# Will this change to a Trainium2 kernel pass its check?

The kernel runs 3 model parts in a row (opt, t5dec, granited) on the 8 cores of one Trainium2 chip. It is written with Tile and Bass and kept as a source tree under src/, which a build step joins into one file. The check builds it, runs it in the instruction-level simulator with the race detector on, and compares the outputs with a reference. The source before the change passes.

## The change

~~~diff
--- a/src/main.py
+++ b/src/main.py
@@ -25,7 +25,7 @@
         t, g = Layer(k, "t5dec", outs[1], broadcasts=True), Layer(k, "granited", outs[2])
         s = opt.setup(k, outs[0], next_rows=t["x"])
         k.stream.give(t, t5dec_plan.units(t))
-        rest = lambda: k.stream.take(t, "rest")
+        rest = lambda arrived: k.stream.take(t, "rest", after=[arrived])
         opt.run(s, t, t5dec_plan.FIRST.values(), later=lambda: self_attention.prepare(t), at_end=rest)
         rows = g["x_nat"][0:BATCH, :]
         with k.exchange.block(t, t5dec_plan.BLOCK, [g["x_nat"]]):
--- a/src/opt/stages.py
+++ b/src/opt/stages.py
@@ -69,6 +69,6 @@
         w.prefetch(behind, sizes, [*s.users["down", 0], *s.users["qkvo", 1]], WINDOWS["next", 1])
         s.plan.add("later", "POOL", 2.0, s.users["up", 1], later, rank=-90)
         s.plan.trace(s.tc)
-        at_end()
+        at_end(s.plan.named(f"d2a.{LAYERS - 1}.{CHUNKS - 1}.1").traced)
         store(s, x)
 
--- a/src/t5dec/plan.py
+++ b/src/t5dec/plan.py
@@ -21,9 +21,8 @@
     "g_c_row": need([1, C], BF16, "self", "units"),
     "g_m_row": need([1, C], BF16, "self", "units"),
     "x": need([P, D], BF16, "opt.attn0", "self"),
-    "mask": need([P, 2, P], BF16, LATER, "self"),
+    **needs(LATER, "self", {"mask": ([P, 2, P],), "g_a": ([P, KT], F32)}),
     **needs("self", "self", {
-        "g_a": ([P, KT], F32),
         **{f"{name}": ([P, 1], F32) for name in ("ssq1", "rs1", "scale1")}, "rsb1": ([P, T], F32),
         "qsT": ([P, 2, T],), "ksT": ([P, 2, T],), "vs": ([P, C],),
         "ss_bias": ([P, HL], F32), "ss_sum": ([P, HL], F32), "ss_p": ([P, HL, P],), "ss_pT": ([P, HL, T],),
--- a/src/t5dec/self_attention.py
+++ b/src/t5dec/self_attention.py
@@ -10,6 +10,7 @@
 from src.t5dec.memory import gains
 def prepare(st):
     st.const.make("identf", "ones", "onesf", "neghalf", "eps6")
+    gains(st, "g_a", "o (p k) -> o k p", 6)
     mask = st.tile("mask")
     for n in range(2):
         causal(st.nc, mask[:, n, :], MASKED)
@@ -18,7 +19,6 @@
     evacuate(st.nc, "DVE", st.tile("xs")[:], st["x"][:, mine])
 def self_attention(st):
     st.warm(WARM_START, 3)
-    gains(st, "g_a", "o (p k) -> o k p", 5)
     square_sums(st.nc, flat(st["kT"]), st["x"][:], st.tile("ssq1")[:])
     x_transposed(st)
     st.warm(WARM_X, 3)
~~~

## Review

The change moves the gains call that fills g_a into prepare, widens the tile's life to LATER, and passes an instruction to the rest take. Lines 28 and 29 of src/main.py show rest as a closure given to opt.run as at_end, and prepare given as later. How does src/opt/stages.py call both?

~~~text
$ cat -n src/opt/stages.py | sed -n '1,80p'
1	from src.common import gathers
2	from src.common.scheduler import Plan
3	from src.common.types import CORES, P
4	from src.opt.attention import attention, out_proj
5	from src.opt.config import CHUNKS, LANES, LAYERS, LOAD_SLACK, PAIRS, SLOW_LOADS, WINDOWS
6	from src.opt.layer import Opt
7	from src.opt.mlp import down, up
8	from src.opt.plan import BANKS, BLOCK, ROTATING
9	from src.opt.prompt import prompt
10	from src.opt.qkv import qkv
11	from src.opt.ranks import rank_of
12	from src.opt.setup import load_vectors, setup_consts
13	from src.opt.sums import combine, out_name
14	from src.opt.traffic import Traffic, key_of
15	from src.opt.weights import Weights
16	def store(s, x):
17	    rows = lambda c: s.out[c * P : (c + 1) * P, :]
18	    others, todo = range(1, CORES), [(c, n) for c in range(1, CHUNKS) for n in range(2)]
19	    by_rank = lambda c, n, r: s.h[c][:].rearrange("p s q i f -> p (s q) i f")[:, r, n]
20	    arrivals = [(key_of(out_name(c, n)), others, 1, [by_rank(c, n, r) for r in others]) for c, n in todo]
21	    def put(i):
22	        if i == 0:
23	            s.nc.sync.dma_start(out=rows(0), in_=s.next_rows[:])
24	        c, n = todo[i]
25	        dst = rows(c).rearrange("t (b q i f) -> t i q b f", b=2, q=PAIRS, i=2)[:, n]
26	        src = s.h[c][:].rearrange("p s (q b) i f -> p (s q) b i f", b=2)[:, :, :, n]
27	        for side in range(2):
28	            s.nc.sync.dma_start(out=dst[:, :, side], in_=src[:, :, side])
29	    gathers.at_rank0(x, arrivals, put)
30	def add_layers(s, w, traffic):
31	    h_ready, prev = prompt(s)
32	    for key in "qkvo":
33	        w.load(key, 0)
34	    for layer in range(LAYERS):
35	        if layer:
36	            start, end = WINDOWS["qkvo", 1]
37	            for n, key in enumerate("qkvo"):
38	                window = [start + (end - start) * k / 4 for k in (n, n + 1)]
39	                w.load(key, layer, after=s.users["prompt"], window=window)
40	        done = [qkv(s, w, layer, c, h_ready[c]) for c in range(CHUNKS)]
41	        if layer == 0:
42	            for op in s.late_loads:
43	                op.hold = s.plan.named("K.0.0.0")
44	                op.deps.append(op.hold)
45	        if layer:
46	            w.load("up", layer, after=s.users["qkvo", 0], window=WINDOWS["up", 1])
47	        else:
48	            w.load("up", 0, window=WINDOWS["up", 0])
49	        mixed = [attention(s, layer, c, done, traffic) for c in range(CHUNKS)]
50	        post = [out_proj(s, w, layer, c, mixed[c], prev[c], traffic) for c in range(CHUNKS)]
51	        hids = [up(s, w, layer, c, post[c][0], traffic) for c in range(CHUNKS)]
52	        w.load("down", layer, after=s.users["up", 0] if layer else s.users["prompt"], window=WINDOWS["down", layer])
53	        parts = [down(s, w, layer, c, hids[c], post[c][1], traffic) for c in range(CHUNKS)]
54	        sums = [combine(s, layer, c, *parts[c], traffic) for c in range(CHUNKS)]
55	        h_ready, prev = [gathered for gathered, _ in sums], [biased for _, biased in sums]
56	def setup(k, out, next_rows):
57	    slots = ROTATING | {name: banks for name, (_, banks) in BANKS.items()} | {"s": 1, "lane": LANES, "slow": SLOW_LOADS}
58	    s = Opt(k, out, Plan(slots, rank_of, SLOW_LOADS, LOAD_SLACK), next_rows)
59	    k.stream.depth = LANES
60	    for stats in s.stats:
61	        s.nc.gpsimd.memset(stats[:], 0.0)
62	    return s
63	def run(s, behind, sizes, later, at_end):
64	    with s.exchange.block(s, BLOCK, [s.next_rows]) as x:
65	        w = Weights(s)
66	        setup_consts(s)
67	        load_vectors(s)
68	        add_layers(s, w, Traffic(s.plan, x))
69	        w.prefetch(behind, sizes, [*s.users["down", 0], *s.users["qkvo", 1]], WINDOWS["next", 1])
70	        s.plan.add("later", "POOL", 2.0, s.users["up", 1], later, rank=-90)
71	        s.plan.trace(s.tc)
72	        at_end()
73	        store(s, x)
~~~

In src/opt/stages.py line 70 adds prepare as a planned POOL op and line 72 calls at_end after trace, before store. What does named mean in src/common/scheduler.py, and in what order are ops placed?

~~~text
$ cat -n src/common/scheduler.py | sed -n '1,80p'
1	from src.common.order import behind
2	class Op:
3	    def __init__(self, name, eng, dur, deps, emit, lat, acquire, release, rank):
4	        self.name, self.eng, self.dur, self.emit = name, eng, dur, emit
5	        self.deps, self.lat = deps, lat
6	        self.acquire, self.release, self.rank = acquire, release, rank
7	        self.tail = 0.0
8	        self.start = self.end = self.traced = None
9	        self.hold = None
10	        self.alone = False
11	class Plan:
12	    HOPS = {("PE", "PE"): 0.2, ("PE", "*"): 0.15, ("*", "PE"): 0.12, ("*", "POOL"): 0.15}
13	    def __init__(self, slots, rank_of, slow_loads, slack):
14	        self.ops, self.rank_of, self.slow_loads, self.slack = [], rank_of, slow_loads, slack
15	        self.slots = {pool: [0.0] * n for pool, n in slots.items()}
16	        self.taken = dict.fromkeys(slots, 0)
17	    def add(self, name, eng, dur, deps=(), emit=None, lat=0.0, acquire=(), release=(), rank=0.0):
18	        rank += self.rank_of(name)
19	        op = Op(name, eng, dur, [d for d in deps if d is not None], emit, lat, acquire, release, rank)
20	        self.ops.append(op)
21	        return op
22	    def named(self, name):
23	        return next(op for op in self.ops if op.name == name)
24	    def _hop(self, a, b):
25	        if a.eng == b.eng:
26	            return 0.0 if a.eng == "PE" else 0.04
27	        for key in ((a.eng, b.eng), (a.eng, "*"), ("*", b.eng)):
28	            if key in self.HOPS:
29	                return self.HOPS[key]
30	        return 0.08
31	    def _tails(self):
32	        for op in reversed(self.ops):
33	            op.tail += op.dur + op.lat
34	            for dep in op.deps:
35	                dep.tail = max(dep.tail, op.tail + self._hop(dep, op))
36	    def order(self, window=0.03):
37	        self._tails()
38	        users = {op: [] for op in self.ops}
39	        missing = {}
40	        for op in self.ops:
41	            missing[op] = len(op.deps)
42	            for dep in op.deps:
43	                users[dep].append(op)
44	        free, held = {}, {}
45	        ready = {op: 0.0 for op in self.ops if not missing[op]}
46	        placed = []
47	        def slot_time(op):
48	            slots = [(self.slots[a], self.taken[a]) for a in op.acquire]
49	            return max((times[n % len(times)] for times, n in slots), default=0.0)
50	        while ready:
51	            best = {}
52	            for op, at in ready.items():
53	                start = max(at, free.get(op.eng, 0.0), slot_time(op))
54	                best.setdefault(op.eng, []).append((start, op))
55	            pick = None
56	            for cands in best.values():
57	                first = min(s for s, _ in cands)
58	                if first == float("inf"):
59	                    continue
60	                start, op = max(((s, o) for s, o in cands if s <= first + window), key=lambda c: c[1].tail + c[1].rank)
61	                if pick is None or start < pick[0]:
62	                    pick = (start, op)
63	            assert pick is not None, "the plan waits for a slot that nothing frees"
64	            start, op = pick
65	            op.start, op.end = start, start + op.dur
66	            free[op.eng] = op.end
67	            del ready[op]
68	            placed.append(op)
69	            for a in op.acquire:
70	                k = self.taken[a] % len(self.slots[a])
71	                self.taken[a] += 1
72	                self.slots[a][k] = float("inf")
73	                held[op, a] = k
74	            for taker, a in op.release:
75	                self.slots[a][held[taker, a]] = op.end + op.lat + 0.1
76	            for user in users[op]:
77	                missing[user] -= 1
78	                if not missing[user]:
79	                    ready[user] = max(d.end + d.lat + self._hop(d, user) for d in user.deps)
80	        assert len(placed) == len(self.ops), "the plan has a cycle"
~~~

The diff moves the gains call in src/t5dec/self_attention.py from self_attention to prepare and changes its last argument from 5 to 6. That file imports gains from src/t5dec/memory.py. What does gains do with its last argument?

~~~text
$ cat -n src/t5dec/memory.py | sed -n '1,60p'
1	import itertools
2	from src.common.evacuate import evacuate, evacuate_split
3	from src.common.gathers import pair, paired
4	from src.common.matmul import column, turn
5	from src.common.types import BF16, F32, KT, P
6	from src.t5dec.config import C, OWN_TILES
7	def gains(st, name, pattern, bank):
8	    out = st.tile(name)
9	    n = out.shape[1]
10	    ps, cols = st.bank(bank, out.shape, F32, f"{name}_ps"), st[f"{name}_row"][:].rearrange(pattern, k=n)
11	    for k in range(n):
12	        column(st.nc, ps[:, k : k + 1], cols[:, k, :], st.const["ones"][0:1, :], k == 0, k == n - 1)
13	    evacuate(st.nc, "DVE", out[:], ps[:])
14	def own_x_columns(st):
15	    ps = st.bank(5, [P, 2, P], BF16, "xsps")
16	    cols = st["xs"][:].rearrange("t (q m) -> t m q", m=2)
17	    turn(st.nc, ps, (cols[:, m, :] for m in range(2)), st.const["ident"][:])
18	    evacuate(st.nc, "DVE", st.tile("xsT")[:], ps[:])
19	def transpose_mem(st, n):
20	    memT = st.tile(f"memT{n}")
21	    slots = st[f"mem{n}"][:].rearrange("r (d k) -> r k d", k=KT)
22	    for part in range(2):
23	        ks = range(8 * part, 8 * part + 8)
24	        ps = st.bank(6 + part, [P, 8, P], BF16, "mps")
25	        turn(st.nc, ps, (slots[:, k, :] for k in ks), st.const["ident"][:])
26	        evacuate_split(st.nc, memT[:, ks.start : ks.stop, :], ps, 5)
27	def share_tiles(st):
28	    for n in range(OWN_TILES):
29	        pair(st.exchange, f"mem{n}", st[f"memT{OWN_TILES + n}"][:], st[f"memT{n}"][:], "shared", apart=True)
30	    for n in range(OWN_TILES):
31	        paired(st.exchange, f"mem{n}", st[f"memT{OWN_TILES + n}"][:])
32	def k_unit(st, j):
33	    ps = st.bank(next(st.unit_banks), [P, 2, P], F32, f"kps{j}")
34	    steps = [(ct, k) for part in range(2) for ct in range(2) for k in range(8 * part, 8 * part + 8)]
35	    for n, (ct, k) in enumerate(steps):
36	        w = st["wck"][:, k, P * ct : P * ct + P]
37	        st.mm(ps[:, ct, :], w, st[f"memT{j}"][:, k, :], start=n == 0, stop=n == len(steps) - 1)
38	    evacuate(st.nc, "ACT", st["kT"][:, :, P * j : P * j + P], ps[:])
39	def v_unit(st, j, parts=(0, 1), bank=None, engine="ACT"):
40	    if 0 in parts:
41	        st.open_values = st.bank(next(st.unit_banks) if bank is None else bank, [P, C], F32, f"vps{j}")
42	    ps = st.open_values
43	    ks = range(0 if 0 in parts else KT // 2, KT if 1 in parts else KT // 2)
44	    pairs = [(st[f"memT{j}"][:, k, :], st["wcv"][:, k, :]) for k in ks]
45	    st.accumulate(ps[:], pairs, start=0 in parts, stop=1 in parts)
46	    if 1 in parts:
47	        evacuate(st.nc, engine, st["v"][:, j, :], ps[:])
48	def start_units(st):
49	    st.unit_banks = itertools.cycle((1, 0))
50	def memory_units(st, order):
51	    for unit in order.split():
52	        kind, j = unit[0], int(unit[1])
53	        if kind in "vw":
54	            v_unit(st, j, ("vw".index(kind),), 0, "DVE")
55	        elif kind == "*":
56	            st.warm(j, 0)
57	        elif kind == "X":
58	            own_x_columns(st)
59	        elif kind == "G":
60	            gains(st, "g_c", "o (q k) -> o k q", 5)
~~~

gains reads the g_a_row tile through a bank that st.bank gives and copies on DVE. Is g_a_row in FIRST of src/t5dec/plan.py, loaded by the prefetch, or in the rest unit?

~~~text
$ cat -n src/t5dec/plan.py | sed -n '79,135p'
79	def _ffn(st, n, desc):
80	    part = lambda src: runs(st.ins[src], KT)[:, 4 * n : 4 * n + 4, :]
81	    return fill(st, f"wg{n}", part("w_gate"), desc=desc) + fill(st, f"wu{n}", part("w_up"), desc=desc)
82	def _down(st, parts):
83	    src = runs(st.ins["w_down"], KF)
84	    return [load for n in parts for load in fill(st, f"wd{n}", src[:, 5 * n : 5 * n + 5, :], desc=DESC_FREE)]
85	FIRST = {"wq": 8192, "wk": 8192, "wv": 8192, "mem0": 4096, "mem1": 4096}
86	def units(st):
87	    row, square, mem = (lambda name, of=of: of(st, name) for of in (_row, _square, _mem))
88	    out = {"wq": lambda: row("g_a") + square("wq"), "wk": lambda: square("wk"), "wv": lambda: square("wv")}
89	    out |= {"mem0": lambda: mem(0), "mem1": lambda: mem(1)}
90	    out["rest"] = lambda: (
91	        square("wck") + mem(2) + row("g_c") + row("g_m") + square("wcv") + mem(3) + square("wo") + square("wcq")
92	    )
93	    out["ffn, first half"] = lambda: _ffn(st, 0, DESC_BUSY) + _ffn(st, 1, DESC_BUSY) + square("wco")
94	    out["ffn, second half"] = lambda: _ffn(st, 2, DESC_FREE) + _ffn(st, 3, DESC_FREE) + _down(st, DOWN_AHEAD)
95	    out["down"] = lambda: _down(st, DOWN_BEHIND)
96	    return out
~~~

The listing of src/common/scheduler.py stops at line 80, before trace is shown. How does trace call emit, and what does traced hold for an op?

~~~text
$ cat -n src/common/scheduler.py | sed -n '80,140p'
80	        assert len(placed) == len(self.ops), "the plan has a cycle"
81	        return placed
82	    def trace(self, tc):
83	        gemms, slow, sends = [], [], []
84	        for op in self.order():
85	            if op.emit is not None:
86	                op.traced = op.emit()
87	            if op.eng == "PE" and op.traced is not None:
88	                gemms.append(op)
89	            if op.hold is not None:
90	                behind(tc, op.traced, op.hold.traced, "leave the DMA engines to others")
91	            if op.alone:
92	                sends.append(op)
93	            if op.acquire == ("slow",):
94	                held = [g for g in gemms[-30:] if g.end <= op.start - self.slack][-1:]
95	                held += sends[-1:] + slow[-self.slow_loads :][: len(slow) >= self.slow_loads]
96	                for before in held:
97	                    behind(tc, op.traced, before.traced, "pace the loads")
98	                slow.append(op)
~~~

src/t5dec/plan.py line 88 puts g_a_row in unit wq, which is in FIRST; src/common/scheduler.py lines 84 to 86 call emits in planned order. Which banks do opt tiles hold in src/opt/plan.py, bank 6 above all?

~~~text
$ cat -n src/opt/plan.py | sed -n '1,80p'
1	from typing import NamedTuple
2	from src.common.arena import need, needs
3	from src.common.exchange import Block
4	from src.common.types import BF16, CORES, D, F32, KT, OWN, P
5	from src.opt.config import CHUNKS, HID, HT, LAYERS, LOCAL, PAIRS, T
6	STAGES = ("attn0", "mlp0", "attn1", "up1", "down1")
7	BANKS = {"acc": (0, 5), "s": (5, 2), "t": (7, 1)}
8	ROTATING = {"sm": 3, "p": 4, "pt": 2, "yp": 2}
9	class Matrix(NamedTuple):
10	    at: int
11	    tiles: int
12	    cols: int
13	    per_load: int
14	    first: str
15	    last: str
16	MATRICES = {
17	    ("q", 0): Matrix(0, KT, OWN, 8, "attn0", "attn0"),
18	    ("k", 0): Matrix(8, KT, OWN, 8, "attn0", "attn0"),
19	    ("v", 0): Matrix(16, KT, OWN, 8, "attn0", "attn0"),
20	    ("o", 0): Matrix(24, 4, D // 2, 2, "attn0", "attn0"),
21	    ("up", 0): Matrix(32, KT, HID, 1, "attn0", "mlp0"),
22	    ("down", 0): Matrix(64, KT, D // 2, 1, "mlp0", "mlp0"),
23	    ("q", 1): Matrix(96, KT, OWN, 4, "mlp0", "attn1"),
24	    ("k", 1): Matrix(104, KT, OWN, 4, "mlp0", "attn1"),
25	    ("v", 1): Matrix(112, KT, OWN, 4, "mlp0", "attn1"),
26	    ("o", 1): Matrix(120, 4, D // 2, 2, "mlp0", "attn1"),
27	    ("up", 1): Matrix(0, KT, HID, 1, "mlp0", "up1"),
28	    ("down", 1): Matrix(32, KT, D // 2, 1, "attn1", "down1"),
29	}
30	VROWS = {}
31	N_VROWS = [0, 0]
32	for _group, _name, _rows in ((0, "b_q", 2), (0, "b_k", 2), (1, "b_v", 2), (1, "b_up", HT)):
33	    VROWS[_name] = (_group, N_VROWS[_group], _rows)
34	    N_VROWS[_group] += _rows * LAYERS
35	OWN_NORMS = ((1, 0), (0, 1), (1, 1))
36	def _weights():
37	    out = {}
38	    for (key, layer), m in MATRICES.items():
39	        for k in range(0, m.tiles, m.per_load):
40	            at = m.at + 2 * k * m.cols / 1024
41	            out[f"{key}{layer}_{k}"] = need([P, m.per_load, m.cols], BF16, m.first, m.last, at)
42	    return out
43	def _chunks(first, last, tiles, n=CHUNKS):
44	    return needs(first, last, {f"{name}{i}": how for name, how in tiles.items() for i in range(n)})
45	def _norms():
46	    return [f"{kind}{layer}{c}" for kind, layer in OWN_NORMS for c in range(CHUNKS)]
47	def _heads():
48	    return [f"{layer}.{c}.{j}" for layer in range(LAYERS) for c in range(CHUNKS) for j in range(2)]
49	TILES = {
50	    **_weights(),
51	    **{f"x_full{c}": need([P, D], BF16, "attn0", "attn0", (64, 100, 104)[c]) for c in range(CHUNKS)},
52	    **{f"x_norm{c}": need([P, D], BF16, "attn0", "attn0", 108 + 4 * c) for c in range(CHUNKS)},
53	    **{f"x_own{c}": need([P, OWN], BF16, "attn0", "attn0", 120 + c / 2) for c in range(CHUNKS)},
54	    **_chunks("attn0", "attn0", {"bn": ([P, 4, 6], F32), "mv": ([P, 2], F32), "rstd": ([P, 1], F32)}),
55	    **needs("attn0", "attn0", {"first_gb": ([P, 2, KT],), "first_gb32": ([P, 2, KT], F32)}),
56	    **needs(None, None, {
57	        **{f"vrow{i}": ([n, P],) for i, n in enumerate(N_VROWS)}, **{f"vcol{i}": ([P, n], F32) for i, n in enumerate(N_VROWS)},
58	        **{f"bias{i}": ([P, OWN],) for i in range(2 * LAYERS)}, "own_gb": ([P, 6, 2],), "own_gb32": ([P, 6, 2], F32),
59	        **{f"tot{tag}": ([P, 32], F32) for tag in _norms()}, **{f"sc{tag}": ([P, 2], F32) for tag in _norms()},
60	    }),
61	    **needs("attn0", "attn1", {
62	        "mask": ([P, T], F32), **{f"{name}{tag}": ([P, 2], F32) for tag in _heads() for name in ("nmin", "rsum")},
63	    }),
64	    **_chunks(None, "t5dec.self", {"h": ([P, 2, PAIRS, 2, P],)}),
65	    **_chunks(None, None, {
66	        "m": ([P, 3, 2, P],), "hid": ([P, 2, HT, P],), "stats": ([P, CORES, 32], F32),
67	    }),
68	    **_chunks("attn0", "up1", {"mix": ([P, 2, 2, P],)}),
69	    **_chunks(None, None, {
70	        "stat": ([P, 32], F32), "stat_t": ([P, 32], F32), "h_src": ([P, 2, P],), "xn": ([P, OWN],),
71	        "res0_": ([P, OWN], F32), "res1_": ([P, OWN], F32),
72	    }),
73	    **_chunks("attn0", "attn1", {"q_t": ([P, 2, P],)}),
74	    **_chunks("attn0", "attn1", {"k_t": ([P, 2, T],), "v": ([P, CHUNKS, OWN],)}, LAYERS),
75	    "sm": need([P, T], F32, "attn0", "attn1", slots=ROTATING["sm"]),
76	    "p": need([P, T], BF16, "attn0", "attn1", slots=ROTATING["p"]),
77	    "pt": need([P, 2, CHUNKS, P], BF16, "attn0", "attn1", slots=ROTATING["pt"]),
78	    "yp": need([P, PAIRS, 2, P], slots=ROTATING["yp"]),
79	}
80	BLOCK = Block(45, tuple(f"{name}{c}" for name in ("h", "m", "mix", "hid", "stats") for c in range(CHUNKS)), LOCAL)
~~~

src/opt/plan.py line 7 gives banks 5 and 6 to s. src/opt/stages.py line 69 gives FIRST and a window to w.prefetch. In src/opt/weights.py, what op and dependencies carry the wq unit with g_a_row, compared with the op later?

~~~text
$ cat -n src/opt/weights.py | sed -n '1,80p'
1	from concourse import bass
2	from src.common.stream import blocks, fill, fill_parts, runs
3	from src.common.types import D, KT, OWN, P
4	from src.opt.config import CHUNKS, HID, LAYERS, PAIRS
5	from src.opt.plan import MATRICES
6	QUARTERS = [slice(i * D // 4, (i + 1) * D // 4) for i in range(4)]
7	def bulk_load(s, name, time, after, emit, lane="lane"):
8	    issue = s.plan.add("W" + name, "SP", 0.47, after, emit, acquire=(lane,))
9	    return s.plan.add("M" + name, "DMA", time, [issue], lat=2.0, release=[(issue, lane)])
10	def own_base(rank):
11	    return (rank % 2) * (D // 2) + (rank // 2) * OWN
12	class Weights:
13	    def __init__(self, s):
14	        self.s, self.nc, self.ins = s, s.nc, s.ins
15	        self.loaded, self.bases = {}, None
16	        s.stream.give(s, self._units())
17	    def _units(self):
18	        s, x = self.s, self.ins["x"]
19	        units = {"x0": lambda: fill_parts(s, "x_full0", [x[0:P, q] for q in QUARTERS], lambda t, i: t[:, QUARTERS[i]])}
20	        for c in range(1, CHUNKS):
21	            units[f"x{c}"] = lambda c=c: fill(s, f"x_full{c}", x[c * P : (c + 1) * P, :])
22	        for i, (layer, name) in enumerate((l, n) for l in range(LAYERS) for n in ("b_o", "b_down")):
23	            row = self.ins[name][layer : layer + 1, :].to_broadcast([P, OWN])
24	            units[f"bias{i}"] = lambda i=i, row=row: fill(s, f"bias{i}", row)
25	        for (key, layer), m in MATRICES.items():
26	            for k in range(0, m.tiles, m.per_load):
27	                units[f"{key}{layer}_{k}"] = lambda key=key, layer=layer, k=k: self._matrix(key, layer, k)
28	        return units
29	    def slot(self, key, layer, k):
30	        n = MATRICES[key, layer].per_load
31	        return self.s[f"{key}{layer}_{k - k % n}"][:, k % n, :]
32	    def _base(self, n, slot):
33	        if self.bases is None:
34	            b = self.nc.sync.snap(self.s.k.rank(self.nc.sync) % 2)
35	            self.bases = {n: [self.nc.sync.snap(side * n) for side in (b, 1 - b)] for n in (HID, OWN, D // 2)}
36	        return self.bases[n][slot]
37	    def _matrix(self, key, layer, k):
38	        src, nk, view = self.ins["w_" + key][layer], MATRICES[key, layer].per_load, None
39	        if key in "qkv" and layer == 0:
40	            src = runs(src, KT)[:, k : k + nk, :]
41	        elif key in ("o", "down"):
42	            n = OWN if key == "o" else HID
43	            slot, m = divmod(k, n // P)
44	            src = blocks(src[bass.ds(self._base(n, slot) + m * P, nk * P), :])
45	        else:
46	            side, q = divmod(k // 2, PAIRS)
47	            src = src[bass.ds(self._base(D // 2, side) + q * OWN, -(-nk // 2) * OWN), :]
48	            if nk == 1:
49	                src = src.rearrange("(p i) f -> p i f", i=2)[:, k % 2 : k % 2 + 1, :]
50	            else:
51	                src, view = src.rearrange("(q p i) f -> p q i f", p=P, i=2), lambda t: t[:].rearrange("p (q i) f -> p q i f", i=2)
52	        return fill(self.s, f"{key}{layer}_{k}", src, view)
53	    def load(self, key, layer, after=(), window=None):
54	        m = MATRICES[key, layer]
55	        time = P * m.per_load * m.cols * 2 / (290e3 if window else 240e3)
56	        self.loaded[key, layer] = []
57	        for k in range(0, m.tiles, m.per_load):
58	            emit = lambda k=k: self.s.stream.take(self.s, f"{key}{layer}_{k}")
59	            hold = [self._milestone(window[0] + (window[1] - window[0]) * k / m.tiles)] if window else []
60	            name, lane = f"{key}.{layer}.0.{k}", "slow" if window else "lane"
61	            self.loaded[key, layer].append(bulk_load(self.s, name, time, [*after, *hold], emit, lane))
62	    def prefetch(self, layer, sizes, after, window):
63	        for n, size in enumerate(sizes):
64	            hold = self._milestone(window[0] + (window[1] - window[0]) * n / len(sizes))
65	            emit = lambda: self.s.stream.advance(layer, 1)
66	            bulk_load(self.s, f"next.1.0.{n}", P * size / 290e3, [*after, hold], emit, "slow")
67	    def _milestone(self, work):
68	        done = 0.0
69	        for op in self.s.plan.ops:
70	            if op.eng == "PE" and op.name[:2] in ("Q.", "K.", "V.", "O.", "U.", "D."):
71	                done += op.dur
72	                if done >= work:
73	                    return op
74	        raise AssertionError("the window lies ahead of the ops added so far")
75	    def ready(self, key, layer):
76	        return self.loaded[key, layer]
~~~

The op d2a is named with layer, chunk and 1 in the diff of src/opt/stages.py, whose line 13 imports combine from src/opt/sums.py. Where is that name created there?

~~~text
$ cat -n src/opt/sums.py | sed -n '1,80p'
1	from concourse import bass
2	from src.common.evacuate import evacuate
3	from src.common.types import ALU, P
4	from src.opt.config import LAYERS
5	from src.opt.norm import own_norm, squares
6	def parts(key, layer):
7	    return [slice(0, 1), slice(1, 2)] if (key, layer) == ("d", LAYERS - 1) else [slice(0, 2)]
8	def spread(s, key, layer, c, opened, closed, res, biased, traffic):
9	    nc, add = s.nc, s.plan.add
10	    evacs, own = [], []
11	    for i in range(2):
12	        def evac(i=i):
13	            if i == 0:
14	                s.live["y", c] = s.tile("yp")
15	            evacuate(nc, "ACT", s.live["y", c][:, :, i, :], s.live[key, c, i][:])
16	        def keep(i=i):
17	            mine = s.live[key, c, i][:, bass.ds(s.own_pair(), 1), :].rearrange("p q f -> p (q f)")
18	            half = res[:, i * P : (i + 1) * P]
19	            nc.vector.tensor_tensor(half, mine, half, op=ALU.add)
20	        acquire = () if i else ("yp",)
21	        evacs.append(add(f"{key}e.{layer}.{c}.{i}", "ACT", 0.57, [closed[i], *evacs], evac, acquire=acquire))
22	        own.append(add(f"{key}k.{layer}.{c}.{i}", "DVE", 0.3, [evacs[-1], biased], keep, release=[(opened[i], "acc")]))
23	    src = lambda: s.live["y", c]
24	    arrived = []
25	    for n, part in enumerate(parts(key, layer)):
26	        release = [(evacs[0], "yp")] if part.stop == 2 else []
27	        arrived.append(traffic.swap(f"{key}2a.{layer}.{c}.{n}", s.m[c], src, evacs[part], release, part))
28	    return arrived, own
29	def total(s, key, layer, c, n, part, arrived, own, res, out, accum=None):
30	    nc, add = s.nc, s.plan.add
31	    cols = slice(part.start * P, part.stop * P)
32	    get = lambda x: s.m[c][:, x, part].rearrange("p i f -> p (i f)")
33	    size = part.stop - part.start
34	    def first():
35	        for x in range(2):
36	            nc.vector.tensor_tensor(res[:, cols], res[:, cols], get(x), op=ALU.add)
37	    def last():
38	        if accum is None:
39	            nc.vector.tensor_tensor(out[:, cols], res[:, cols], get(2), op=ALU.add)
40	        else:
41	            nc.vector.scalar_tensor_tensor(out, res[:], 1.0, get(2), ALU.mult, ALU.add, accum_out=accum)
42	    a = add(f"{key}R.{layer}.{c}.{n}", "DVE", 0.25 + 0.3 * size, [arrived, *own[part]], first)
43	    return add(f"{key}x.{layer}.{c}.{n}", "DVE", 0.16 + 0.13 * size, [a, s.c_stats], last)
44	def combine(s, layer, c, arrived, own, traffic):
45	    nc, add = s.nc, s.plan.add
46	    st = s.stat[c]
47	    if layer == LAYERS - 1:
48	        return finish(s, layer, c, arrived, own, traffic), None
49	    e = total(s, "d", layer, c, 0, slice(0, 2), arrived[0], own, s.res[0][c], s.res[1][c][:], st[:, 0:1])
50	    apply, gathered = own_norm(s, 0, layer + 1, c, s.res[1][c], [e, squares(s, layer, c, s.res[1][c], e)], traffic)
51	    emit = lambda: nc.vector.tensor_tensor(s.res[1][c][:], s.res[1][c][:], s.bias[2 * layer + 2][:], op=ALU.add)
52	    return gathered, add(f"x2b.{layer}.{c}", "DVE", 0.42, [apply, s.c_bias[2 * layer + 2]], emit, rank=-20)
53	def out_name(c, n):
54	    return f"out.{LAYERS - 1}.{c}.{n}"
55	def finish(s, layer, c, arrived, own, traffic):
56	    by_rank = s.h[c][:].rearrange("p s q i f -> p (s q) i f")
57	    out = by_rank[:, 0].rearrange("p i f -> p (i f)")
58	    halves = parts("d", layer)
59	    sums = [total(s, "d", layer, c, n, part, arrived[n], own, s.res[0][c], out) for n, part in enumerate(halves)]
60	    if c == 0:
61	        traffic.hand_over(f"next.{layer}.{c}", s.next_rows[:], out, sums)
62	    else:
63	        for n in range(len(halves)):
64	            traffic.collect(out_name(c, n), by_rank[:, :, n], [sums[n]])
~~~

src/opt/sums.py line 27 passes the name with d2a to traffic.swap. Which op in src/opt/traffic.py carries that name, and what does its emit return?

~~~text
$ cat -n src/opt/traffic.py | sed -n '1,80p'
1	from src.common import gathers, handover
2	from src.common.exchange import BY_RANK, TURN
3	from src.opt.config import LATE
4	SHARE = (2.2, 2.2)
5	FORWARD = (0.9, 1.8)
6	TINY = (0.2, 3.0)
7	PAIR = (0.5, 1.6)
8	SWAP = (1.3, 2.6)
9	COLLECT = (1.2, 2.4)
10	def key_of(name):
11	    kind, _, *rest = name.split(".")
12	    if kind in ("stat", "h", "fwdh"):
13	        rest = rest[:1]
14	    kind = kind.removeprefix("o").removeprefix("d") if kind.endswith("2a") else kind
15	    return (kind, *rest)
16	class Traffic:
17	    def __init__(self, plan, x):
18	        self.plan, self.x = plan, x
19	    def _op(self, name, emit, deps, times, release=()):
20	        trigger = self.plan.add(name, "POOL", 0.15, deps, emit)
21	        return self.plan.add(f"net.{name}", "DMA", times[0], [trigger], lat=times[1] + LATE, release=release, rank=50)
22	    def gather(self, name, pairs, deps):
23	        x, key = self.x, key_of(name)
24	        def emit():
25	            total = sum(x.broadcast(key, dst, src, BY_RANK, TURN) for dst, src in pairs)
26	            return x.arrive(key, total, [dst for dst, _ in pairs])
27	        return self._op(name, emit, deps, TINY)
28	    def _two_steps(self, name, far, near, deps):
29	        first = self._op(name, far, deps, SHARE)
30	        first.deps[0].alone = True
31	        return [first, self._op("fwd." + name, near, [first], FORWARD)]
32	    def share(self, name, buf, src, deps):
33	        far = lambda: gathers.share(self.x, key_of(name), buf, src)
34	        near = lambda: gathers.forward(self.x, key_of("fwd" + name), buf)
35	        return self._two_steps(name, far, near, deps)
36	    def hand_over(self, name, rows, own, deps):
37	        return self._two_steps(name, *handover.by_side(self.x, name, rows, own), deps)[1]
38	    def pair(self, name, dst, src, deps):
39	        x, key = self.x, key_of(name)
40	        def emit():
41	            gathers.pair(x, key, dst, src)
42	            gathers.paired(x, key, dst)
43	        return self._op(name, emit, deps, PAIR)
44	    def swap(self, name, buf, get_src, deps, release, part):
45	        emit = lambda: gathers.swap(self.x, key_of(name), ("read", name), buf, get_src(), part)
46	        return self._op(name, emit, deps, SWAP, release)
47	    def collect(self, name, buf, deps):
48	        key = key_of(name)
49	        emit = lambda: gathers.to_rank0(self.x, (key, key), buf[:, 0], lambda rank: buf[:, rank], itself=False)
50	        return self._op(name, emit, deps, COLLECT)
~~~

src/opt/traffic.py lines 20 and 44 to 46 show that the op named d2a is the POOL trigger, and its emit is gathers.swap; those lines do not show what swap returns. Does swap in src/common/gathers.py return an instruction or None?

~~~text
$ grep -rnE 'def |return|wait_inc|acquire|send\(|settle|release\(|behind' src/common/gathers.py
5:def pair(x, key, dst, src, local=TURN, apart=False):
6:    x.send(lambda arm, rank: [Transfer(rank ^ SIBLING, src, dst, key, DIE)], local, apart=apart)
7:def paired(x, key, dst):
8:    return x.arrive(key, count(DIE), [dst])
9:def share(x, key, buf, src, by_side=False):
10:    def transfers(arm, rank):
12:        return [Transfer(rank ^ n, src, dst, key, engines) for n, engines in TO_SIDE_AND_SELF.items()]
13:    x.send(transfers, TURN)
15:    return x.arrive(key, sum(map(count, TO_SIDE_AND_SELF.values())), [got])
16:def forward(x, key, buf, by_side=False):
18:    def transfers(arm, rank):
20:        return [Transfer(rank ^ SIBLING, half(src), half(dst), key, DIE)]
21:    x.send(transfers, TURN, sources=[buf] if by_side else None)
22:    return x.arrive(key, count(DIE), [buf if by_side else buf[:, 1]])
23:def swap(x, key, read, buf, src, part):
24:    def transfers(arm, rank):
26:        return [Transfer(rank ^ n, *ends(n), key, engines) for n, engines in TO_SIDE.items()]
27:    x.send(transfers, read, sources=[src[:, :, part]])
28:    x.release(read)
29:    return x.arrive(key, sum(map(count, TO_SIDE.values())), [buf[:, :, part]])
30:def to_rank0(x, keys, src, dst, itself):
31:    x.send(
36:def at_rank0(x, arrivals, store):
42:def all_gather(x, key, dst, src_rows, dst_rows, rows=32):
43:    def transfers(arm, rank):
45:        return [
50:    x.send(transfers)
51:    return x.arrive(key, 2 * CORES, [dst])
~~~

Swap returns a value: src/common/gathers.py line 29 returns what x.arrive gives, after x.release on line 28; whether that value is an instruction was not shown. Which windows does src/opt/config.py give for the wq load with g_a_row beside the U matmuls?

~~~text
$ cat -n src/opt/config.py | sed -n '1,60p'
1	from src.common.types import ALL8, CORES, P
2	T = 384
3	HID = 8192 // CORES
4	LAYERS = 2
5	CHUNKS = T // P
6	HT = HID // P
7	COL = 1 / 1950
8	EPS = 1e-05
9	PAIRS = CORES // 2
10	WARM_UP = 13
11	WINDOWS = {
12	    ("up", 0): (1, 17),
13	    ("down", 0): (20, 39),
14	    ("qkvo", 1): (48, 53),
15	    ("up", 1): (62, 95),
16	    ("down", 1): (95, 125),
17	    ("next", 1): (101, 125),
18	}
19	LOCAL = 5
20	LATE = 0.0
21	LANES = 8
22	SLOW_LOADS = 3
23	LOAD_SLACK = 20.0
24	MASKED = 1e30
25	def input_shard_spec():
26	    owner = ("hbm", "core_a", "core_b")
27	    spec = dict.fromkeys(("w_q", "w_k", "w_v", "w_up"), (None, None, ALL8))
28	    spec |= dict.fromkeys(("b_q", "b_k", "b_v", "b_up"), (None, ALL8))
29	    spec |= dict.fromkeys(("b_o", "g_m", "b_m", "b_down"), (None, owner))
30	    return spec | dict.fromkeys(("w_o", "w_down"), (None, ("core_a", "core_b"), "hbm"))
~~~

src/opt/config.py line 17 starts the next window at 101, counted in PE work by src/opt/weights.py lines 67 to 73, and layer 1's U ops run from about 101 to 126 of that work, so the wq load is likely placed before the last U op. For bank 6, where does src/opt/attention.py take and release s, and do the mixed results depend on its readers?

~~~text
$ grep -rnE 'add\(|bank|live|release|acquire|users|return|traffic|append' src/opt/attention.py
12:        s.live["sm", c, j, r] = sm = s.tile("sm", [P, n])
13:        min_of_negated(nc, nmin[:, one], sm[:], s.live["s", c, j, r][:], mask)
15:        s.live["p", c, j, r] = p = s.tile("p", [P, n])
16:        exp_rows(nc, p[:], s.live["sm", c, j, r][:], nmin[:, one], -1.0, rsum[:, one])
18:        p = s.live["p", c, j, r]
20:    release = [(scores, "s")] if r == 1 else ()
21:    b = add(f"max.{tag}.{r}", "DVE", 0.08 + n * 0.00104, [scores, s.c_mask], row_max, acquire=("sm",), release=release)
22:    e = add(f"exp.{tag}.{r}", "ACT", 0.28 + n * 0.00083, [b], expo, acquire=("p",), release=[(b, "sm")])
23:    return e, lambda: add(f"norm.{tag}.{r}", "DVE", 0.34 + n * 0.00026, [e], norm)
24:def attention(s, layer, c, done, traffic):
33:                s.live["s", c, j, r] = s.bank("s", [P, n])
37:                nc.tensor.matmul(s.live["s", c, j, r][:], q, k, start=True, stop=True)
39:        a = add(f"S.{tag}", "PE", n * COL + 0.08, deps, scores, acquire=("s",))
43:            s.live["pt", c, j] = ps = s.bank("t", [P, 2, nk, P], BF16)
46:                    nc.tensor.transpose(ps[:, r, k, :], s.live["p", c, j, r][:, k * P : (k + 1) * P], s.const["ident"][:])
47:        t = add(f"PT.{tag}", "PE", 2 * n * COL + 0.08, probs, turned, acquire=("t",), release=[(e, "p") for e in exps])
49:            s.live["pts", c, j] = pt = s.tile("pt", [P, 2, nk, P])
50:            evacuate(nc, "DVE", pt[:], s.live["pt", c, j][:])
51:        u = add(f"PTe.{tag}", "DVE", 0.14 + 2 * n * 0.00052, [t], unturn, acquire=("pt",), release=[(t, "t")])
53:            s.live["mix", c, j] = ps = s.bank("acc", [P, P])
54:            pt = s.live["pts", c, j]
61:        m = add(f"PV.{tag}", "PE", nk * 0.07 + 0.1, deps, mix, acquire=("acc",), release=[(u, "pt")])
62:        emit = lambda j=j: evacuate(nc, "ACT", s.mix[c][:, 0, j, :], s.live["mix", c, j][:], bias=s.vec("b_v", layer, j))
63:        mixed.append(add(f"mixe.{tag}", "ACT", 0.33, [m, s.c_vcol[1]], emit, release=[(m, "acc")]))
65:    return mixed, traffic.pair(f"mix.{layer}.{c}.0", sibling, own, mixed)
66:def out_proj(s, w, layer, c, mixed, prev, traffic):
72:            s.live["o", c, i] = ps = s.bank("acc", [P, PAIRS, P])
73:            return accumulate(nc, ps[:], ((s.mix[c][:, k // 2, k % 2, :], wt(k, i)) for k in range(4)))
75:        done[i] = add(f"O.{layer}.{c}.{i}", "PE", 4 * 4 * P * COL, [*deps, done.get(0)], mm, acquire=("acc",))
76:    s.users["qkvo", layer] += done.values()
77:    arrived, own = spread(s, "o", layer, c, done, list(done.values()), s.res[1][c], prev, traffic)
79:    apply, gathered = own_norm(s, 1, layer, c, s.res[0][c], [e, squares(s, layer, c, s.res[0][c], e)], traffic)
81:    biased = add(f"x1b.{layer}.{c}", "DVE", 0.42, [apply, s.c_bias[2 * layer + 1]], emit, rank=-20)
82:    return gathered, biased
~~~

Lines 20, 21 and 39 of src/opt/attention.py show each s pair freed by the max op of r 1, before its own exp, PT, PV and mixe, so U.1 follows the bank 6 readers. Open remain the exact byte of g_a and what lowering makes of a dependency on an arrival. Does the changed kernel pass?

## Verdict

1. The change fills g_a in prepare, through bank 6, with life from LATER to t5dec.self, and makes rest follow d2a.1.2.1.
2. Source: the wq unit carries g_a_row (src/t5dec/plan.py 88). Its load needs users down 0 and qkvo 1; later needs users up 1. The load is likely traced first, and PE then likely waits for it. The exact schedule was not computed. A reversed order would be a bad read; this risk weighs most.
3. Bank 6: opt gives s banks 5 and 6. In attention.py the max readers come before mixed, which out_proj and U follow. acc holds 0 to 4 and t holds 7.
4. ones: prepare makes it before gains reads it.
5. Bytes: the offset of g_a was not computed, so capacity and a spot over mix stay open, weighed as unlikely.
6. Order: swap returns the arrival (gathers.py 29), traced at scheduler.py 86 before at_end. The pacing at lines 91 to 97 already takes share arrivals as earlier instructions. Lowering of that dependency was not read. Rest adds no send, and the swap sends that the arrival of d2a counts do not need it, so a deadlock is unlikely.
7. Outcome: passes.

Forecast: passes.

## The check

~~~text
tile_stack_opt_t5dec_granited.py: 49 modules, 2517 lines
Relative error of output 0 in the simulator: 5.267e-03
Relative error of output 1 in the simulator: 6.729e-03
Relative error of output 2 in the simulator: 7.735e-03
1 passed
~~~

## What the pass rests on

The kernel passed, so the g_a bytes, the dependency on the arrival and the load order of g_a_row held in this run. The load order is the safety to be tested. Which lines in lib/concourse treat a read of a tile that nothing has written?

~~~text
$ grep -rnE 'uninitiali[sz]ed|never written|unwritten|before it is written|not been written|no writer' lib/concourse
(library or docs, not printed)
~~~

By lib/concourse/bass_interp_rust.pyi lines 453 to 465, the simulator by default raises on a read of unwritten bytes or of another tensor's. Does moving g_a_row from unit wq to rest make the gains read in prepare fail there?

The early gains call is safe because unit wq, which prefetch takes inside the plan, loads g_a_row before the op later is traced. The patch moves that row into unit rest, which at_end takes in src/opt/stages.py after the whole plan is traced, so nothing has written g_a_row when PE reads it in column. The later load likely waits for PE instead. The simulator should reject the read; the build could also refuse it.

~~~diff
--- a/src/t5dec/plan.py
+++ b/src/t5dec/plan.py
@@ -84,10 +84,10 @@
 FIRST = {"wq": 8192, "wk": 8192, "wv": 8192, "mem0": 4096, "mem1": 4096}
 def units(st):
     row, square, mem = (lambda name, of=of: of(st, name) for of in (_row, _square, _mem))
-    out = {"wq": lambda: row("g_a") + square("wq"), "wk": lambda: square("wk"), "wv": lambda: square("wv")}
+    out = {"wq": lambda: square("wq"), "wk": lambda: square("wk"), "wv": lambda: square("wv")}
     out |= {"mem0": lambda: mem(0), "mem1": lambda: mem(1)}
     out["rest"] = lambda: (
-        square("wck") + mem(2) + row("g_c") + row("g_m") + square("wcv") + mem(3) + square("wo") + square("wcq")
+        square("wck") + mem(2) + row("g_a") + row("g_c") + row("g_m") + square("wcv") + mem(3) + square("wo") + square("wcq")
     )
     out["ffn, first half"] = lambda: _ffn(st, 0, DESC_BUSY) + _ffn(st, 1, DESC_BUSY) + square("wco")
     out["ffn, second half"] = lambda: _ffn(st, 2, DESC_FREE) + _ffn(st, 3, DESC_FREE) + _down(st, DOWN_AHEAD)
~~~

Bad read: the build should succeed, and the simulator should stop at a PE matmul that reads g_a_row, whose bytes are likely uninitialized or last written through another tensor. No data race and no deadlock is expected.

~~~text
tile_stack_opt_t5dec_granited.py: 49 modules, 2517 lines
E   concourse.bass_interp.WorkerFailure: Worker process crashed during simulation: 1 (exit code 1), 2 (exit code 1), 3 (exit code 1), 4 (exit code 1), 5 (exit code 1), 6 (exit code 1), 7 (exit code 1), 8 (exit code 1)
E   Worker 1 raised RuntimeError: Attempt to read data for sbuf tensor g_a_row_14477 (id: 282) accessed memory that's potentially conflicting with
E     - sm_9606 (debug: Some(OpDebugInfo(OpDebugInfoData { op_name: None, tensorizer_id: None, filename: Some("tile_stack_opt_t5dec_granited.py"), lineno: Some(93), bass_funcname: Some("common_arena__Memory.tile"), kernel_name: Some("test_tile_stack_opt_t5dec_granited:timed_kernel"), 
E     - sm_9648 (debug: Some(OpDebugInfo(OpDebugInfoData { op_name: None, tensorizer_id: None, filename: Some("tile_stack_opt_t5dec_granited.py"), lineno: Some(93), bass_funcname: Some("common_arena__Memory.tile"), kernel_name: Some("test_tile_stack_opt_t5dec_granited:timed_kernel"), 
E     - sm_9912 (debug: Some(OpDebugInfo(OpDebugInfoData { op_name: None, tensorizer_id: None, filename: Some("tile_stack_opt_t5dec_granited.py"), lineno: Some(93), bass_funcname: Some("common_arena__Memory.tile"), kernel_name: Some("test_tile_stack_opt_t5dec_granited:timed_kernel"), 
E    [len(self.mem_ids) = 591]
E   caused by RuntimeError: in instruction I-29995: OpDebugInfo(OpDebugInfoData { op_name: None, tensorizer_id: None, filename: Some("tile_stack_opt_t5dec_granited.py"), lineno: Some(283), bass_funcname: Some("common_matmul__column"), kernel_name: Some("test_tile_stack_opt_t5dec_granited:timed_kernel"), 
E   (The other workers' errors are in this exception's `raised`, and on stderr.)
1 failed
~~~

## Why

In the version that passed, unit wq in src/t5dec/plan.py loads g_a_row, and the prefetch takes the FIRST units inside opt's plan. prepare, emitted by the op later of the same plan, reads the row through column. The planned order of the two was not printed; the runs fit the load coming first.

The try moved only this row, into unit rest, which at_end takes after s.plan.trace in src/opt/stages.py. Worker 1 then stopped in common_matmul__column: its read of g_a_row potentially conflicted with sm. This bears out the load's place as a condition of the pass. The runs do not isolate bank 6, the lifetime of g_a or the dependency on d2a.

In these runs, g_a_row loaded through unit wq held, and g_a_row loaded through rest, taken after prepare's read was traced, failed.

Read before the verdict: src/opt/stages.py:1-80, src/common/scheduler.py:1-80, src/t5dec/memory.py:1-60, src/t5dec/plan.py:79-135, src/common/scheduler.py:80-140, src/opt/plan.py:1-80, src/opt/weights.py:1-80, src/opt/sums.py:1-80, src/opt/traffic.py:1-80, src/opt/config.py:1-60.
